# Will this change to a Trainium2 kernel pass its check?

The kernel runs 3 model parts in a row (eva02, sana, gemma270) on the 8 cores of one Trainium2 chip. It is written with Tile and Bass and kept as a source tree under src/, which a build step joins into one file. The check builds it, runs it in the instruction-level simulator with the race detector on, and compares the outputs with a reference. The source before the change passes.

## The change

~~~diff
--- a/src/eva02/attention.py
+++ b/src/eva02/attention.py
@@ -60,10 +60,10 @@
     s.pe.wait(*mix.s_read[0][0])
     warm(0, 2)
     rows = mx.rows(1, 6)
+    lanes = [(s.dve, s.dve.n)]
     mix.open(1, [])
     warm(7, 2)
     mix.divide(0, 2, end, on_act=False)
-    lanes = [(s.dve, s.dve.n)]
     end = mix.chunk(1, 3, rows, between=lambda r: warm(7, 3) if r == 1 else None)
     for i in range(2):
         s.hold(*mix.s_read[i][0], env.arena.pairs[i])
--- a/src/eva02/mlp_in.py
+++ b/src/eva02/mlp_in.py
@@ -9,12 +9,12 @@
     env.rows.wait(s)
     s.pe.wait_dma(env.sem("x_own"), 16)
     env.vec_a.transpose(s, c.ident, 0, 3)
-    env.vec_b.transpose(s, c.ident, 0, 4, lane=s.act)
+    env.vec_b.transpose(s, c.ident, 0, 2, lane=s.act)
     for ch in range(2):
         c5 = half(ch)
         env.rows.open(c.ones, ar.bank(ch), "e_b_o", c5)
         nc.tensor.matmul(ar.bank(ch), c.ident, t["x_own"][:, c5], start=False, stop=False)
-    spin(nc, s, ar, 2, c.ident, t["x_own"][:, 0:512], 12, [])
+    spin(nc, s, ar, 5, c.ident, t["x_own"][:, 0:512], 12, [])
 def out_projection(env, s, t):
     nc, ar = env.nc, env.arena
     norm = RowNorm(env, s, "e_m", EPS)
@@ -26,7 +26,7 @@
     for n, _ in loads:
         env.stream.give(s, n, p)
     norm.finish()
-    spin(nc, s, ar, 2, env.consts.ident, t["own"][:].rearrange("p a b -> p (a b)")[:, 0:512], 8, [])
+    spin(nc, s, ar, 5, env.consts.ident, t["own"][:].rearrange("p a b -> p (a b)")[:, 0:512], 8, [])
     return norm
 def second_norm(env, s, t, norm):
     s.act.wait(s.dve, env.vec_a.ready)
~~~

## Review

The change moves the lanes entry in attention.py and alters bank numbers 4 to 2 and 2 to 5 in mlp_in.py. Which files make up src/, so that the transposes and the spin helper can be located?

~~~text
$ wc -l src/*
     1 src/NAME
   206 src/build.py
    26 src/common/arena.py
    36 src/common/consts.py
    25 src/common/env.py
    44 src/common/exchange.py
    52 src/common/lanes.py
     9 src/common/linear.py
    29 src/common/norm.py
     6 src/common/ops.py
    15 src/common/outputs.py
    16 src/common/rowbias.py
    73 src/common/stream.py
    31 src/common/turn.py
    38 src/common/vectors.py
     7 src/common/warm.py
    75 src/eva02/attention.py
    10 src/eva02/config.py
    54 src/eva02/gate.py
    93 src/eva02/hidden.py
    24 src/eva02/layer.py
    14 src/eva02/loads.py
    77 src/eva02/mixing.py
    49 src/eva02/mlp_in.py
   100 src/eva02/own_norm.py
    39 src/eva02/plan.py
    59 src/eva02/project.py
    42 src/eva02/scores.py
     6 src/eva02/tables.py
    63 src/gemma270/attend.py
    39 src/gemma270/cache.py
     6 src/gemma270/config.py
    30 src/gemma270/hand.py
    32 src/gemma270/layer.py
    32 src/gemma270/leave.py
    12 src/gemma270/loads.py
    75 src/gemma270/mlp.py
    26 src/gemma270/plan.py
    68 src/gemma270/project.py
    10 src/gemma270/rms.py
    17 src/main.py
    75 src/sana/attend.py
    12 src/sana/config.py
    87 src/sana/enter.py
    90 src/sana/layer.py
    12 src/sana/loads.py
    87 src/sana/mlp.py
    21 src/sana/plan.py
    54 src/schedule.py
  2104 total
~~~

In the listing mlp_in.py has 49 lines and src/common holds vectors.py, warm.py and lanes.py. What does mlp_in.py show as a whole, in particular which banks its helpers use around the three changed calls?

~~~text
$ cat -n src/eva02/mlp_in.py | sed -n '1,49p'
1	from src.common.linear import accumulate
2	from src.common.norm import RowNorm
3	from src.common.turn import Turner
4	from src.common.warm import spin
5	from src.eva02.config import EPS, half
6	from src.eva02.gate import products
7	def open_residual(env, s, t):
8	    nc, ar, c = env.nc, env.arena, env.consts
9	    env.rows.wait(s)
10	    s.pe.wait_dma(env.sem("x_own"), 16)
11	    env.vec_a.transpose(s, c.ident, 0, 3)
12	    env.vec_b.transpose(s, c.ident, 0, 4, lane=s.act)
13	    for ch in range(2):
14	        c5 = half(ch)
15	        env.rows.open(c.ones, ar.bank(ch), "e_b_o", c5)
16	        nc.tensor.matmul(ar.bank(ch), c.ident, t["x_own"][:, c5], start=False, stop=False)
17	    spin(nc, s, ar, 2, c.ident, t["x_own"][:, 0:512], 12, [])
18	def out_projection(env, s, t):
19	    nc, ar = env.nc, env.arena
20	    norm = RowNorm(env, s, "e_m", EPS)
21	    loads = [env.stream.take(s) for _ in range(3)]
22	    for ch in range(2):
23	        c5 = half(ch)
24	        p = s.pe.sig(accumulate(nc, s, ar.bank(ch), [(t["own"][:, k, :], loads[k // 3][1][:, k % 3, c5]) for k in range(8)], opened=True))
25	        norm.chunk(ar.bank(ch), (s.pe, p))
26	    for n, _ in loads:
27	        env.stream.give(s, n, p)
28	    norm.finish()
29	    spin(nc, s, ar, 2, env.consts.ident, t["own"][:].rearrange("p a b -> p (a b)")[:, 0:512], 8, [])
30	    return norm
31	def second_norm(env, s, t, norm):
32	    s.act.wait(s.dve, env.vec_a.ready)
33	    s.dve.wait(s.dve, env.vec_a.ready)
34	    nc, ar, xh, v, pair = env.nc, env.arena, t["xh_m"], env.vec_a, env.arena.pairs[0]
35	    q = [norm.apply(xh[:, i * 256:i * 256 + 256], pair[:, i * 256:i * 256 + 256]) for i in range(4)]
36	    tiles = [(xh[:, k * 128:k * 128 + 128], q[k // 2], v("e_g_m", k), v("e_b_m", k), t["h2T"][:, k, :]) for k in range(8)]
37	    turner = Turner(nc, s, ar, env.consts.ident, tiles, [2, 3, 6, 7], lanes=(s.act, s.dve))
38	    turner.pair(0)
39	    turner.pair(1)
40	    env.normed = q[3]
41	    return turner
42	def run(env, s, t):
43	    open_residual(env, s, t)
44	    turner = second_norm(env, s, t, out_projection(env, s, t))
45	    loads = {}
46	    products(env, s, t, loads, 0, 2, turner)
47	    s.uses(t["own"], t["x_own"], t["xh_m"])
48	    s.reads(env.consts.half, env.vec_a.cols, env.rows.tile)
49	    return loads
~~~

The listing gave attention.py 75 lines, and the change moves its lanes assignment upward. Which calls lie between the old and the new place of lanes, and where are lanes and end consumed afterwards?

~~~text
$ cat -n src/eva02/attention.py | sed -n '1,75p'
1	from src.common.warm import spin
2	from src.eva02.mixing import Mixing
3	from src.eva02.project import K, Q, V, Projections
4	from src.eva02.scores import Maxima
5	from src.eva02.tables import table
6	from src.gemma270 import cache
7	def run(env, s, t):
8	    pr, mx, mix = Projections(env, s, t), Maxima(env, s, t), Mixing(env, s, t)
9	    warm = lambda bank, n: spin(env.nc, s, env.arena, bank, env.consts.ident, t["raw"][:, K, 0:512], n, [])
10	    pr.finish((K, 0))
11	    table(env, s, t, 0)
12	    trig = table(env, s, t, 1)
13	    s.dve.wait(s.dve, trig)
14	    s.pool.wait(s.dve, trig)
15	    pr.finish((Q, 0))
16	    pr.turn((K, 0))
17	    pr.finish((K, 1))
18	    pr.turn((Q, 0))
19	    env.stream.lift("start", s, s.pe, pr.last)
20	    pr.matmuls((V, 0), range(2))
21	    pr.turn((K, 1))
22	    pr.matmuls((V, 0), range(2, 5))
23	    for u in ((K, 0), (Q, 0)):
24	        s.pe.wait(*pr.turned[u])
25	    mx.unit(0, 0, 0, [pr.read[K, 1]])
26	    pr.finish((V, 0), range(5, 8))
27	    mx.unit(1, 0, 1, [pr.read[V, 0], pr.read[Q, 0]])
28	    s.pe.wait(s.dve, trig)
29	    pr.matmuls((Q, 1), range(4))
30	    mx.unit(2, 0, 0)
31	    pr.finish((Q, 1), range(4, 8))
32	    mx.unit(3, 0, 1)
33	    pr.matmuls((V, 1), range(3))
34	    pr.turn((Q, 1), on_pool=True)
35	    s.pe.wait(*pr.turned[K, 1])
36	    mx.unit(0, 1, 0)
37	    pr.finish((V, 1), range(3, 8))
38	    cache.load_values(env, s, t, s.pe, pr.last)
39	    mx.unit(1, 1, 1)
40	    pr.values(0, 6, pr.free[6])
41	    mx.unit(2, 1, 0)
42	    pr.values(1, 4, [pr.read[V, 1], pr.read[Q, 1]])
43	    s.pe.wait(*pr.free[7][0])
44	    warm(7, 3)
45	    mx.unit(3, 1, 1)
46	    warm(7, 8)
47	    mx.read[3] = [pr.read["val", 0]]
48	    s.pe.wait(*pr.turned[Q, 1])
49	    mx.prepare(0)
50	    rows = mx.rows(0, 6)
51	    mix.open(0, mx.read[0] + mx.read[1])
52	    warm(7, 2)
53	    s.pe.wait(*pr.read["val", 1])
54	    def between(r):
55	        if r == 1:
56	            warm(4, 4)
57	        mx.unit(4 + r // 2, r % 2, 3)
58	    end = mix.chunk(0, 2, rows, between)
59	    mx.prepare(1)
60	    s.pe.wait(*mix.s_read[0][0])
61	    warm(0, 2)
62	    rows = mx.rows(1, 6)
63	    mix.open(1, [])
64	    warm(7, 2)
65	    mix.divide(0, 2, end, on_act=False)
66	    lanes = [(s.dve, s.dve.n)]
67	    end = mix.chunk(1, 3, rows, between=lambda r: warm(7, 3) if r == 1 else None)
68	    for i in range(2):
69	        s.hold(*mix.s_read[i][0], env.arena.pairs[i])
70	    mix.divide(1, 3, end, on_act=True)
71	    s.hold(s.act, s.act.n, t["recip"])
72	    s.reads(env.consts.half, env.consts.first)
73	    lanes += [(s.pe, end), (s.act, s.act.n - 1), (s.pool, s.pool.n)]
74	    names = ("expand", "a0", "a1", "a2", "a3", "b0", "b1", "b2", "b3", "w_gain", "bias", "raw", "trig", "turn_a", "turn_b", "qk", "val", "probs", "m_row", "max_part", "max_neg", "max_t", "V")
75	    s.hold_all(lanes, *(t[n] for n in names))
~~~

The listing gave vectors.py 38 lines, and the change alters an argument of transpose on vec_b. What does the fourth argument of transpose select, and which waits and increments does the method issue?

~~~text
$ cat -n src/common/vectors.py | sed -n '1,38p'
1	from src.common.ops import BF16, F32
2	class Vectors:
3	    def __init__(self, tc, arena, name, at, entries, overlap=False):
4	        self.nc, self.arena, self.entries, self.overlap, self.col, n = tc.nc, arena, entries, overlap, {}, 0
5	        for key, vec in entries:
6	            self.col[key] = n
7	            n += -(-vec.shape[0] // 128)
8	        self.n = n
9	        self.rows = arena.place(name + "_rows", [128, 128], BF16, "consts", at + 512)
10	        self.cols = arena.place(name + "_cols", [128, 128], F32, "consts", at)
11	        self.landed, self.total = tc.alloc_semaphore(name), 0
12	    def load(self, s, queue, clear):
13	        if clear:
14	            queue.wait_ge(s.dve.sem, s.dve.sig(self.nc.vector.memset(self.rows[:], 0.0)))
15	        s.uses(self.rows)
16	        for key, vec in self.entries:
17	            at, full = self.col[key], vec.shape[0] // 128
18	            if full:
19	                queue.dma_start(out=self.rows[at:at + full, :], in_=vec[0:full * 128].rearrange("(k p) -> k p", p=128)).then_inc(self.landed, 16)
20	                self.total += 16
21	            if vec.shape[0] % 128 and self.overlap:
22	                queue.dma_start(out=self.rows[at + full:at + full + 1, :], in_=vec[vec.shape[0] - 128:].unsqueeze(0)).then_inc(self.landed, 16)
23	                self.total += 16
24	            elif vec.shape[0] % 128:
25	                queue.dma_start(out=self.rows[at + full:at + full + 1, 0:vec.shape[0] % 128], in_=vec[full * 128:].unsqueeze(0)).then_inc(self.landed, 16)
26	                self.total += 16
27	    def transpose(self, s, ident, ready, bank, lane=None):
28	        lane = lane or s.dve
29	        s.pe.wait_dma(self.landed, self.total)
30	        s.pe.wait(s.dve, ready)
31	        ps = self.arena.bank16(bank)[:, 0:self.n]
32	        n = s.pe.sig(self.nc.tensor.transpose(ps, self.rows[0:self.n, :], ident[0:self.n, 0:self.n]))
33	        lane.wait(s.pe, n)
34	        s.uses(self.rows, self.cols)
35	        self.ready = lane.sig(self.nc.scalar.copy(self.cols[:, 0:self.n], ps) if lane is s.act else self.nc.vector.tensor_copy(self.cols[:, 0:self.n], ps))
36	        return self.ready
37	    def __call__(self, key, k=0):
38	        return self.cols[:, self.col[key] + k:self.col[key] + k + 1]
~~~

The listing gave warm.py 7 lines, the likely home of spin. Which bank does spin write, and does it wait for anything before it writes?

~~~text
$ cat -n src/common/warm.py | sed -n '1,7p'
1	def spin(nc, s, arena, bank, lhsT, rhs, n, ready):
2	    for w in ready:
3	        s.pe.wait(*w)
4	    width = rhs.shape[-1]
5	    for _ in range(n):
6	        v = nc.tensor.matmul(arena.bank(bank)[:, 0:width], lhsT, rhs, start=True, stop=True)
7	    return s.pe.sig(v)
~~~

The listing gave lanes.py 52 lines, the likely home of the n counters that the moved line reads. How do n, wait and hold count and order instructions across engines?

~~~text
$ cat -n src/common/lanes.py | sed -n '1,52p'
1	from contextlib import contextmanager
2	class Lane:
3	    def __init__(self, eng, sem):
4	        self.eng, self.sem, self.n, self.seen = eng, sem, 0, {}
5	    def sig(self, inst):
6	        inst.then_inc(self.sem, 1)
7	        self.n += 1
8	        return self.n
9	    def wait(self, other, n):
10	        if n > self.seen.get(id(other), 0):
11	            self.seen[id(other)] = n
12	            self.eng.wait_ge(other.sem, n)
13	    def wait_dma(self, sem, n):
14	        self.eng.wait_ge(sem, n)
15	class Section:
16	    def __init__(self, nc, sems):
17	        self.pe, self.act, self.dve, self.pool = (
18	            Lane(e, s) for e, s in zip((nc.tensor, nc.scalar, nc.vector, nc.gpsimd), sems)
19	        )
20	        self.done, self.all, self.read, self.late, self.norm_read = {}, [], [], [], {}
21	    def hold(self, lane, n, *tensors):
22	        self.done.setdefault((lane.sem, n), []).extend(t[:] for t in tensors)
23	    def hold_all(self, waits, *tensors):
24	        for w in waits:
25	            self.hold(*w, *tensors)
26	    def uses(self, *tensors):
27	        self.all.extend(tensors)
28	    def reads(self, *tensors):
29	        self.read.extend(tensors)
30	    def close(self):
31	        first = max(self.pe.n - 1, 1)
32	        for tensor, given in self.late:
33	            if not given():
34	                self.hold(self.pe, first, tensor)
35	        self.hold(self.dve, 1, *self.read)
36	        lanes = [x for x in (self.pe, self.act, self.dve, self.pool) if x.n]
37	        for x in lanes:
38	            self.hold(x, x.n, *self.all)
39	        return self.done
40	class Lanes:
41	    def __init__(self, tc):
42	        self.tc = tc
43	        self.sets = [[tc.alloc_semaphore(f"{e}{i}") for e in ("pe", "act", "dve", "pool")] for i in range(2)]
44	        self.turn = 0
45	    @contextmanager
46	    def section(self, name):
47	        s = Section(self.tc.nc, self.sets[self.turn])
48	        self.turn ^= 1
49	        done = {}
50	        with self.tc.tile_critical(name=name, done=done):
51	            yield s
52	            done.update(s.close())
~~~

These files showed that spin itself puts no wait on PE when ready is empty, and that lanes sets done counts. Hazards: early release of tiles read by mix.divide on DVE, bank 2 read by ACT against Turner, bank 5 against earlier readers. What do divide, open and chunk issue?

~~~text
$ cat -n src/eva02/mixing.py | sed -n '1,77p'
1	import concourse.bass as bass
2	from src.common.ops import FN, MULT
3	from src.eva02.config import SCALE, half
4	ROWS = [slice(0, 64), slice(64, 128)]
5	PROBS = 6
6	class Mixing:
7	    def __init__(self, env, s, t):
8	        self.s, self.t, self.nc, self.ar, self.c = s, t, env.nc, env.arena, env.consts
9	        self.odd = env.nc.vector.partition_id() % 2
10	        self.n, self.s_read, self.p_read, self.rec_read = 0, [[], []], [None] * PROBS, []
11	    def open(self, ch, waits):
12	        for w in waits:
13	            self.s.pe.wait(*w)
14	        self.ahead = [self._dots(ch, r) for r in range(2)]
15	    def chunk(self, ch, out_pair, waits, between=None):
16	        for w in waits:
17	            self.s.pe.wait(*w)
18	        exps = []
19	        for r in range(9):
20	            if r < 8:
21	                exps.append(self._scores(ch, r))
22	                if between:
23	                    between(r)
24	            if r > 0:
25	                self._products(r - 1, out_pair, exps[r - 1])
26	        return self.s.pe.n
27	    def _dots(self, ch, r):
28	        k, c5 = self.n % 2, half(ch)
29	        self.n += 1
30	        for w in self.s_read[k]:
31	            self.s.pe.wait(*w)
32	        for h in range(2):
33	            qk = self.t["qk"]
34	            self.nc.tensor.matmul(self.ar.pairs[k][:, half(h)], qk[ROWS[h], 1, r * 128:r * 128 + 128], qk[ROWS[h], 0, c5], start=True, stop=False)
35	        return k, (self.n - 1) % PROBS
36	    def _scores(self, ch, r):
37	        nc, s, t = self.nc, self.s, self.t
38	        k, slot = self.ahead[r] if r < 2 else self._dots(ch, r)
39	        c5 = half(ch)
40	        for h in range(2):
41	            v = nc.tensor.matmul(self.ar.pairs[k][:, half(h)], self.c.first[ROWS[h], :], t["m_row"][ROWS[h], c5], start=False, stop=True)
42	        p = s.pe.sig(v)
43	        if self.p_read[slot]:
44	            s.act.wait(*self.p_read[slot])
45	        s.act.wait(s.pe, p)
46	        a = s.act.sig(nc.scalar.activation(out=t["probs"][:, slot].rearrange("p h c -> p (h c)"), in_=self.ar.pairs[k][:, :], func=FN.Exp, scale=SCALE))
47	        self.s_read[k] = [(s.act, a)]
48	        return slot, a
49	    def _products(self, r, out_pair, exp):
50	        nc, s, t = self.nc, self.s, self.t
51	        slot, a = exp
52	        s.pe.wait(s.act, a)
53	        for b in range(2):
54	            for h in range(2):
55	                lhs = self.c.ones[:, 0:64] if b else t["val"][:, r, h * 64:h * 64 + 64]
56	                v = nc.tensor.matmul(self.ar.pairs[out_pair][ROWS[h], b * 512:b * 512 + 512], lhs, t["probs"][:, slot, h, :], start=r == 0, stop=r == 7)
57	        self.p_read[slot] = (s.pe, s.pe.sig(v))
58	    def divide(self, ch, out_pair, ready, on_act):
59	        nc, s, t, rec = self.nc, self.s, self.t, self.t["recip"]
60	        o = self.ar.pairs[out_pair]
61	        if on_act:
62	            for w in self.rec_read:
63	                s.act.wait(*w)
64	            s.act.wait(s.pe, ready)
65	            a = s.act.sig(nc.scalar.activation(out=rec[:], in_=o[:, 512:1024], func=FN.Ln))
66	            s.act.wait(s.act, a)
67	            a = s.act.sig(nc.scalar.activation(out=rec[:], in_=rec[:], func=FN.Exp, scale=-1.0))
68	            s.dve.wait(s.act, a)
69	        else:
70	            s.dve.wait(s.pe, ready)
71	            a = s.dve.sig(nc.vector.reciprocal(out=rec[:], in_=o[:, 512:1024]))
72	            s.dve.wait(s.dve, a)
73	        odd = self.odd if ch == 0 else 1 - self.odd
74	        out = t["mix"][:].rearrange("p (s two) c -> p two s c", two=2)[:, bass.ds(odd, 1)]
75	        n = s.dve.sig(nc.vector.tensor_tensor(out=out, in0=o[:, 0:512].rearrange("p (o s c) -> p o s c", o=1, s=4), in1=rec[:].rearrange("p (o s c) -> p o s c", o=1, s=4), op=MULT))
76	        self.rec_read = [(s.dve, n)]
77	        s.hold(s.dve, n, o, t["mix"], rec)
~~~

Three hazards stand: the earlier DVE count in lanes, bank 2 between the vec_b copy on ACT and Turner, and bank 5 against earlier and later users. Which banks do rows, prepare and unit in scores.py use, and which tiles does DVE touch?

~~~text
$ cat -n src/eva02/scores.py | sed -n '1,42p'
1	from src.common.ops import MAX, MULT, X
2	from src.eva02.config import half as columns
3	ROWS = [slice(0, 64), slice(64, 128)]
4	class Maxima:
5	    def __init__(self, env, s, t):
6	        self.s, self.t, self.nc, self.ar, self.c = s, t, env.nc, env.arena, env.consts
7	        self.read = {}
8	    def unit(self, i, half, pair, free=()):
9	        nc, s, qk, banks = self.nc, self.s, self.t["qk"], self.ar.pairs[pair]
10	        for w in list(free) + self.read.get(pair, []):
11	            s.pe.wait(*w)
12	        for h in range(2):
13	            r = ROWS[h]
14	            v = nc.tensor.matmul(banks[:, columns(h)], qk[r, 0, i * 128:i * 128 + 128], qk[r, 1, columns(half)], start=True, stop=True)
15	        p = s.pe.sig(v)
16	        s.dve.wait(s.pe, p)
17	        n = s.dve.sig(nc.vector.tensor_reduce(out=self.t["max_part"][:, i, half], in_=banks[:].rearrange("p (h c) -> p h c", h=2), axis=X, op=MAX))
18	        self.read[pair] = [(s.dve, n)]
19	    def prepare(self, ch):
20	        nc, s, t = self.nc, self.s, self.t
21	        i4 = slice(ch * 4, ch * 4 + 4)
22	        s.dve.wait(s.dve, s.dve.n)
23	        n = s.dve.sig(nc.vector.tensor_tensor(out=t["max_t"][:], in0=t["max_part"][:, i4, 0], in1=t["max_part"][:, i4, 1], op=MAX))
24	        s.dve.wait(s.dve, n)
25	        self.ready = s.dve.sig(nc.vector.tensor_scalar(out=t["max_neg"][:, :, i4].rearrange("p h i -> p i h"), in0=t["max_t"][:], scalar1=-1.0, scalar2=None, op0=MULT))
26	    def rows(self, ch, bank):
27	        nc, s, t = self.nc, self.s, self.t
28	        for w in self.read[bank // 2]:
29	            s.pe.wait(*w)
30	        s.pe.wait(s.dve, self.ready)
31	        ps = self.ar.bank(bank)
32	        for h in range(2):
33	            for j in range(4):
34	                v = nc.tensor.matmul(ps[h * 64:h * 64 + 1, j * 128:j * 128 + 128], t["max_neg"][:, h, ch * 4 + j:ch * 4 + j + 1], self.c.ident, start=True, stop=True)
35	        p = s.pe.sig(v)
36	        c5 = columns(ch)
37	        s.dve.wait(s.pe, p)
38	        s.act.wait(s.pe, p)
39	        n = s.dve.sig(nc.vector.tensor_copy(t["m_row"][0:1, c5], ps[0:1, :]))
40	        a = s.act.sig(nc.scalar.copy(t["m_row"][64:65, c5], ps[64:65, :]))
41	        self.read[bank // 2] = [(s.dve, n), (s.act, a)]
42	        return self.read[bank // 2]
~~~

For bank 2, mlp_in.py line 37 hands banks 2, 3, 6 and 7 to Turner with lanes ACT and DVE. Which waits does Turner put on PE before its first write to bank 2?

~~~text
$ cat -n src/common/turn.py | sed -n '1,31p'
1	from src.common.ops import ADD, FN, MULT
2	class Turner:
3	    def __init__(self, nc, s, arena, ident, tiles, banks, free=(), lanes=None):
4	        self.nc, self.s, self.arena, self.ident, self.tiles, self.banks = nc, s, arena, ident, tiles, banks
5	        self.got, self.readers, self.free, self.lanes = [], {}, free, lanes or (s.dve, s.act)
6	    def pair(self, i):
7	        nc, s, bank = self.nc, self.s, self.banks[i % len(self.banks)]
8	        for w in self.readers.get(bank, self.free):
9	            s.pe.wait(*w)
10	        part = self.tiles[2 * i:2 * i + 2]
11	        for j, (src, ready, *_) in enumerate(part):
12	            s.pe.wait(*ready)
13	            p = src.shape[-1]
14	            v = nc.tensor.transpose(self.arena.bank16(bank)[0:p, j * 128:j * 128 + 128], src, self.ident)
15	        n = s.pe.sig(v)
16	        lane = self.lanes[i % len(self.lanes)]
17	        lane.wait(s.pe, n)
18	        for j, (src, ready, g, b, dst) in enumerate(part):
19	            ps = self.arena.bank16(bank)[0:src.shape[-1], j * 128:j * 128 + 128]
20	            if lane is s.act:
21	                v = nc.scalar.activation(out=dst, in_=ps, func=FN.Identity, scale=g, bias=b) if g is not None else nc.scalar.copy(dst, ps)
22	            elif g is not None:
23	                v = nc.vector.tensor_scalar(out=dst, in0=ps, scalar1=g, scalar2=b, op0=MULT, op1=ADD)
24	            else:
25	                v = nc.vector.tensor_copy(dst, ps)
26	            self.got.append((lane, lane.sig(v)))
27	        self.readers[bank] = [self.got[-1]]
28	    def all(self):
29	        for i in range(-(-len(self.tiles) // 2)):
30	            self.pair(i)
31	        return self.got
~~~

mlp_in.py lines 35 to 37 pass the results of norm.apply to Turner as its readiness counts. On which engines do chunk, finish and apply of RowNorm run, and what do they wait on?

~~~text
$ cat -n src/common/norm.py | sed -n '1,29p'
1	from src.common.ops import F32, FN, MULT, SUB
2	def scratch(arena, name, at):
3	    p = lambda n, w, o: arena.place(f"{name}_{n}", [128, w], F32, "consts", at + o)
4	    return {"st": p("st", 36, 0), "mv": p("mv", 2, 160), "rs": p("rs", 1, 192)}
5	class RowNorm:
6	    def __init__(self, env, s, site, eps):
7	        self.site = site
8	        self.nc, self.s, self.m, self.eps, self.n = env.tc.nc, s, env.norms[site], env.consts.eps[eps], 0
9	        s.uses(*self.m.values())
10	        s.reads(env.consts.small)
11	    def chunk(self, src, *ready):
12	        i, self.n = self.n, self.n + 1
13	        for w in ready:
14	            self.s.dve.wait(*w)
15	        if i == 0 and self.s.norm_read.get(self.site):
16	            self.s.dve.wait(*self.s.norm_read[self.site])
17	        self.last = self.s.dve.sig(self.nc.vector.bn_stats(out=self.m["st"][:, 6 * i:6 * i + 6], in_=src))
18	        return self.last
19	    def finish(self):
20	        nc, s, m = self.nc, self.s, self.m
21	        s.dve.wait(s.dve, self.last)
22	        a = s.dve.sig(nc.vector.bn_aggr(out=m["mv"][:], in_=m["st"][:, 0:6 * self.n]))
23	        s.act.wait(s.dve, a)
24	        self.ready = s.act.sig(nc.scalar.activation(out=m["rs"][:], in_=m["mv"][:, 1:2], func=FN.Abs_reciprocal_sqrt, bias=self.eps, scale=1.0))
25	    def apply(self, out, src):
26	        s, m = self.s, self.m
27	        s.dve.wait(s.act, self.ready)
28	        s.norm_read[self.site] = (s.act, self.ready)
29	        return s.dve, s.dve.sig(self.nc.vector.tensor_scalar(out=out, in0=src, scalar1=m["mv"][:, 0:1], scalar2=m["rs"][:, 0:1], op0=SUB, op1=MULT))
~~~

For bank 5, mlp_in.py line 46 calls products from gate.py after the second spin. Which banks does products write or read, and what orders them?

~~~text
$ cat -n src/eva02/gate.py | sed -n '1,54p'
1	from src.common.linear import accumulate
2	from src.common.ops import FN, MULT
3	from src.eva02.config import CHUNK, chunk
4	ORDER = (((0, 0), 2), ((0, 1), 3), ((1, 0), 0), ((1, 1), 1), ((0, 2), 2), ((1, 2), 3))
5	def keep_residual(env, s, t, turner):
6	    nc, ar = env.nc, env.arena
7	    for i, x in enumerate(turner.got[1::2]):
8	        s.hold(*x, t["h2T"], ar.pairs[(1, 1, 3, 3)[i]])
9	    nc.scalar.preload_act_table_set("silu_and_others")
10	    s.act.wait(*env.normed)
11	    a = s.act.sig(nc.scalar.copy(t["x2"][:], ar.pairs[0][:, :]))
12	    s.hold(s.act, a, t["x2"], ar.pairs[0])
13	def products(env, s, t, loads, first, last, turner=None):
14	    nc, ar, c = env.nc, env.arena, env.consts
15	    silu, hid, read = {}, {}, {}
16	    turns = {1: lambda: turner.pair(2), 2: lambda: turner.pair(3)}
17	    for n in range(first, last):
18	        (tile, j), pair = ORDER[n]
19	        src, banks, done = t[("h2T", "h2T_par")[tile]], (2 * pair, 2 * pair + 1), []
20	        if j not in loads:
21	            loads[j] = [env.stream.take(s) for _ in range(2)]
22	        for w in read.get(pair, []):
23	            s.pe.wait(*w)
24	        for i in range(2):
25	            env.rows.open(c.ones, ar.bank(banks[i])[:, 0:CHUNK], ("e_b_gate", "e_b_up")[i], chunk(j))
26	        for i in range(2):
27	            pairs = [(src[:, k, :], loads[j][i][1][:, k, :]) for k in range(8)]
28	            ready, before = (turner.got, turns if n == i == 0 else None) if turner else ((), None)
29	            done.append(s.pe.sig(accumulate(nc, s, ar.bank(banks[i])[:, 0:CHUNK], pairs, True, ready, before)))
30	            if n == i == 0:
31	                keep_residual(env, s, t, turner)
32	            if tile:
33	                env.stream.give(s, loads[j][i][0], done[i])
34	        if n == 0:
35	            env.stream.lift("h_mlp", s, s.pe, done[1])
36	        out = t["hid"][:, tile, chunk(j)]
37	        s.act.wait(s.pe, done[0])
38	        if n - 3 in hid:
39	            s.act.wait(s.dve, hid[n - 3])
40	        silu[n] = s.act.sig(nc.scalar.activation(out=t["silu"][:, n % 3], in_=ar.bank(banks[0])[:, 0:CHUNK], func=FN.Silu))
41	        s.dve.wait(s.pe, done[1])
42	        s.dve.wait(s.act, silu[n])
43	        hid[n] = s.dve.sig(nc.vector.tensor_tensor(out=out, in0=ar.bank(banks[1])[:, 0:CHUNK], in1=t["silu"][:, n % 3], op=MULT))
44	        s.dve.wait(s.dve, hid[n])
45	        stat = s.dve.sig(nc.vector.bn_stats(out=t["stat"][:, tile, 6 * j:6 * j + 6], in_=out))
46	        read[pair] = [(s.dve, hid[n])]
47	    for pair, readers in read.items():
48	        s.hold_all(readers, ar.pairs[pair])
49	    s.hold(s.dve, stat, t["stat"], t["hid"], t["silu"])
50	def rest(env, s, t, loads):
51	    products(env, s, t, loads, 2, 6)
52	    env.nc.scalar.preload_act_table_set("abs_reciprocal_sqrt_and_small")
53	    s.uses(t["h2T"], t["h2T_par"])
54	    s.reads(env.consts.half, env.rows.tile)
~~~

mlp_in.py and attention.py both take tiles from t, whose placement was not shown. Where does plan.py place the tiles that attention.py names on line 74, and which tiles share their bytes?

~~~text
$ cat -n src/eva02/plan.py | sed -n '1,39p'
1	from src.common.ops import BF16, F32
2	PLAN = {
3	    "trig": ([128, 2, 1024], BF16, "work", 0),
4	    "expand": ([128, 2, 1024], BF16, "work", 4096),
5	    "angles": ([128, 2, 8, 32], BF16, "work", 8192),
6	    "raw": ([128, 3, 1024], BF16, "work", 9216),
7	    "x4": ([128, 4, 1024], BF16, "work", 15360),
8	    "xh": ([128, 2, 1024], BF16, "work", 9216),
9	    "w_gain": ([128, 3, 8, 128], BF16, "work", 23552),
10	    "turn_a": ([128, 2, 512], F32, "work", 15360),
11	    "turn_b": ([128, 2, 512], F32, "work", 19456),
12	    "probs": ([128, 6, 2, 512], BF16, "work", 23552),
13	    "recip": ([128, 512], F32, "work", 35840),
14	    "x_own": ([128, 1024], BF16, "work", 39936),
15	    "xh_m": ([128, 1024], BF16, "work", 37888),
16	    "bias": ([128, 3], F32, "work", 44032),
17	    "bias16": ([128, 8], BF16, "work", 44064),
18	    "x2": ([128, 1024], F32, "work", 0),
19	    "h2T": ([128, 8, 128], BF16, "land", 17472),
20	    "silu": ([128, 3, 448], BF16, "work", 6144),
21	    "hid": ([128, 2, 1344], BF16, "work", 8832),
22	    "hidT": ([128, 2, 11, 128], BF16, "work", 14208),
23	    "y": ([128, 1152], BF16, "work", 19840),
24	    "part_out": ([128, 1024], BF16, "work", 37888),
25	    "stat": ([128, 2, 18], F32, "consts", 5952),
26	    "stat_all": ([128, 2, 2, 18], F32, "consts", 6112),
27	    "own": ([128, 8, 128], BF16, "land", 0),
28	    "h2T_par": ([128, 8, 128], BF16, "land", 2048),
29	    "part_in": ([128, 1024], BF16, "land", 4096),
30	    "stat_par": ([128, 2, 18], F32, "land", 6144),
31	    "val": ([128, 8, 128], BF16, "cache", 18432),
32	    "qk": ([128, 2, 1024], BF16, "cache", 20480),
33	    "m_row": ([128, 1024], BF16, "cache", 24576),
34	    "mix": ([128, 8, 128], BF16, "cache", 26624),
35	    "max_part": ([128, 8, 2, 2], F32, "cache", 28672),
36	    "max_neg": ([128, 2, 8], BF16, "cache", 28800),
37	    "max_t": ([128, 4, 2], F32, "cache", 28864),
38	}
39	PLAN |= {f"{h}{i}": ([128, 8, 128], BF16, "cache", 8192 * n + 2048 * i) for n, h in enumerate("ab") for i in range(4)}
~~~

plan.py places recip at work 35840 and probs at work 23552, and mix at cache 26624. The lines before it show divide naming mix, recip and a PSUM pair on DVE, apply waiting on the ACT count, and bank 5 opened by products. Does the changed kernel pass the build, the race detector and the comparison?

## Verdict

1. The change reads lanes' DVE count before mix.divide(0), moves vec_b's transpose from bank 4 to bank 2, and moves both spins from bank 2 to bank 5.
2. Early release: the count now ends at rows(1), whose last DVE signal is the m_row copy (scores.py 39). Later DVE work is the two divides, which touch a PSUM pair, recip and mix (mixing.py 71-77). None stands in names; divide holds them itself. Probs ends at 23552 + 6*2*512*2 = 35840, where recip starts. PE, ACT and Pool counts stay.
3. Bank 2: ACT copies vec_b out (vectors.py 35). Turner's first write waits on apply's DVE count (turn.py 12), apply waits on the ACT count of finish (norm.py 27), and that count comes after the vec_b copy's increment. This closes the overwrite. The old spin would have written bank 2 during the copy, but it moved too.
4. Bank 5: divide(0) holds pair 2 at its DVE count (mixing.py 77). Within mlp_in.py's run, the next writers of bank 5 after the spins are products' matmuls on PE; its DVE reader waits for done[1] (gate.py 41).
5. No wait cycle appears, since waits still point backward. The likely result is a pass.

Forecast: passes.

## The check

~~~text
tile_stack_eva02_sana_gemma270.py: 47 modules, 1946 lines
Relative error of output 0 in the simulator: 4.780e-03
Relative error of output 1 in the simulator: 4.270e-03
Relative error of output 2 in the simulator: 5.745e-03
1 passed
~~~

## What the pass rests on

The check passed, with relative errors of 4.780e-03, 4.270e-03 and 5.745e-03. The bank of the first spin in open_residual appears to carry most of the safety, since vec_b's copy on ACT now reads bank 2. What does the check report when that one spin returns to bank 2?

The move of the first spin to bank 5 keeps PE out of bank 2 while ACT copies vec_b's transpose from it (vectors.py 35). The spin has an empty ready list, so the call itself puts no wait on PE before its matmuls. With the spin back in bank 2, they overwrite the transposed columns with nothing ordering them after the copy. Turner's wait on apply comes later on PE and holds back what PE issues behind it, not the spin issued before it. The race detector should name a write on PE against a read on ACT in pair1.

~~~diff
--- a/src/eva02/mlp_in.py
+++ b/src/eva02/mlp_in.py
@@ -14,7 +14,7 @@
         c5 = half(ch)
         env.rows.open(c.ones, ar.bank(ch), "e_b_o", c5)
         nc.tensor.matmul(ar.bank(ch), c.ident, t["x_own"][:, c5], start=False, stop=False)
-    spin(nc, s, ar, 5, c.ident, t["x_own"][:, 0:512], 12, [])
+    spin(nc, s, ar, 2, c.ident, t["x_own"][:, 0:512], 12, [])
 def out_projection(env, s, t):
     nc, ar = env.nc, env.arena
     norm = RowNorm(env, s, "e_m", EPS)
~~~

Data race: the build should complete, then the race detector should raise RaceCondition on pair1 between a spin matmul on PE and the vec_b copy on ACT, at warm.py line 6 and vectors.py line 35.

~~~text
tile_stack_eva02_sana_gemma270.py: 47 modules, 1946 lines
E   concourse.bass_interp.WorkerRaceCondition: Worker process crashed during simulation: 1 (exit code 1), 2 (exit code 1), 3 (exit code 1), 4 (exit code 1), 5 (exit code 1), 6 (exit code 1), 7 (exit code 1), 8 (exit code 1)
E   Worker 1 raised bass_rust.PsumBankConflict: PSUM bank conflict (core 0): Activation READ(pair1) and the earlier PE WRITE(pair1) both use PSUM bank 2, partitions 0-31, and nothing orders them: the earlier instruction is PE instruction #497 and engine Activation is only synchronized with PE instructions through #492. Two engines may not access one 2048-byte PSUM bank within the same 32-partition quadrant at the same time, reads included and whether or not their bytes overlap (here partitions 0-127 on PE and 0-127 on Activation): the bank is one single-ported RAM per partition and the hardware does not arbitrate. On trn2 the NEFF runs to completion and NRT reports TRAINIUM_NC_ERROR_TYPE_PSUM_COLLISION (NRT_EXEC_COMPLETED_WITH_ERR, code 1004), a colliding read can return corrupted data and a colliding Activation or DVE write is mostly dropped; measured for every pairing of a PE write, an Activation read or write and a DVE read or write in one block, clean across quadrants and across banks. Order the two with a semaphore wait, or put them on different banks. (neuron-cc's scheduler fen
E   Prior Instruction I-5265 :  PE Matmult out=[dt.float32@pair1_set:[[1024, 128], [1, 512]]] in=[dt.bfloat16@timed_kernel/x_own_151_set:[[1024, 128], [1, 512]], dt.bfloat16@timed_kernel/tables_b_109_set:[[384, 128], [1, 128]]] start_tensor_calc=True stop_tensor_calc=True tile_size=(128, 128) tile_position=(0, 0)  layer=timed_kernel
E   Current Instruction I-5260 : ACT TensorCopy wait:S[act1]>=26 out=[dt.float32@timed_kernel/vec_b_cols_117_set:[[128, 128], [1, 57]]] in=[dt.bfloat16@pair1_set:[[2048, 128], [1, 57]]]  update:S[act0]++1 layer=timed_kernel
E   Prior WRITE AP: PhysicalAccessPattern(ap=[[1024, 128], [1, 512]], offset=0, dtype=dt.float32, dynamic_ap_info=None, memref='pair1', memsetref='pair1_set', shape_register=None, bass_ap=None)
E   Current READ AP: PhysicalAccessPattern(ap=[[2048, 128], [1, 57]], offset=0, dtype=dt.bfloat16, dynamic_ap_info=None, memref='pair1', memsetref='pair1_set', shape_register=None, bass_ap=None)
E   Prior Instruction Traceback:
E     File "test_sim_stack_eva02_sana_gemma270.py", line 1161, in test_tile_stack_eva02_sana_gemma270
E       _rtest()
E     File "test_sim_stack_eva02_sana_gemma270.py", line 867, in test_tile_stack_eva02_sana_gemma270
E       _ret = tile_stack_eva02_sana_gemma270_kernel(tc, ins, outs)
E     File "src/main.py:17, in tile_stack_eva02_sana_gemma270_kernel
E       schedule__run(common_env__Env(tc, common_arena__Arena(tc.nc, ctx), ins), outs)
E     File "src/schedule.py:42, in schedule__run
E       sana_layer__enter_section(env, t, ex, eva02_layer__run(env, t, ex))
E     File "src/eva02/layer.py:13, in eva02_layer__run
E       loads = eva02_mlp_in__run(env, s, t)
E     File "src/eva02/mlp_in.py:43, in eva02_mlp_in__run
E       eva02_mlp_in__open_residual(env, s, t)
E     File "src/eva02/mlp_in.py:17, in eva02_mlp_in__open_residual
E       common_warm__spin(nc, s, ar, 2, c.ident, t["x_own"][:, 0:512], 12, [])
E     File "src/common/warm.py:6, in common_warm__spin
E       v = nc.tensor.matmul(arena.bank(bank)[:, 0:width], lhsT, rhs, start=True, stop=True)
E   Current Instruction Traceback:
E     File "test_sim_stack_eva02_sana_gemma270.py", line 1161, in test_tile_stack_eva02_sana_gemma270
E       _rtest()
E     File "test_sim_stack_eva02_sana_gemma270.py", line 867, in test_tile_stack_eva02_sana_gemma270
E       _ret = tile_stack_eva02_sana_gemma270_kernel(tc, ins, outs)
E     File "src/main.py:17, in tile_stack_eva02_sana_gemma270_kernel
E       schedule__run(common_env__Env(tc, common_arena__Arena(tc.nc, ctx), ins), outs)
E     File "src/schedule.py:42, in schedule__run
E       sana_layer__enter_section(env, t, ex, eva02_layer__run(env, t, ex))
E     File "src/eva02/layer.py:13, in eva02_layer__run
E       loads = eva02_mlp_in__run(env, s, t)
E     File "src/eva02/mlp_in.py:43, in eva02_mlp_in__run
E       eva02_mlp_in__open_residual(env, s, t)
E     File "src/eva02/mlp_in.py:12, in eva02_mlp_in__open_residual
E       env.vec_b.transpose(s, c.ident, 0, 2, lane=s.act)
E     File "src/common/vectors.py:35, in transpose
E       self.ready = lane.sig(self.nc.scalar.copy(self.cols[:, 0:self.n], ps) if lane is s.act else self.nc.vector.tensor_copy(self.cols[:, 0:self.n], ps))
E   (The other workers' errors are in this exception's `raised`, and on stderr.)
1 failed
~~~

## Why

In src/eva02/mlp_in.py the change puts vec_b's transpose into bank 2, from which ACT copies it (src/common/vectors.py line 35), and sends the spin issued behind it in open_residual, whose ready list is empty, to bank 5. So built, the kernel passed. With that spin alone returned to bank 2, worker 1 raised PsumBankConflict on pair1, bank 2: the spin's matmul was PE instruction #497, while ACT at the vec_b copy was synchronized with PE only through #492. The runs do not isolate the earlier DVE count in attention.py, the second spin's bank, or Turner's wait through apply.

In open_residual, vec_b's copy and the unordered spin behind its transpose held in different banks, 4 and 2 before the change and 2 and 5 after it, and failed when both used bank 2.

Read before the verdict: src/eva02/mlp_in.py:1-49, src/eva02/attention.py:1-75, src/common/vectors.py:1-38, src/common/warm.py:1-7, src/common/lanes.py:1-52, src/eva02/mixing.py:1-77, src/eva02/scores.py:1-42, src/common/turn.py:1-31, src/common/norm.py:1-29, src/eva02/gate.py:1-54, src/eva02/plan.py:1-39.
